# Will this change to a Trainium2 kernel pass its check?

The kernel runs 3 model parts in a row (fnetl, yuan, dsdec) on the 8 cores of one Trainium2 chip. It is written with Tile and Bass and kept as a source tree under src/, which a build step joins into one file. The check builds it, runs it in the instruction-level simulator with the race detector on, and compares the outputs with a reference. The source before the change passes.

## The change

~~~diff
--- a/src/common/layout.py
+++ b/src/common/layout.py
@@ -1,19 +1,11 @@
 from src.common.stream import Load
-NAMES = {"": "yuan", "3": "dsdec"}
-EARLY = 3
 def cols(block):
     return slice(128 * block, 128 * block + 128)
-def load(kit, place, name, pieces=1, columns=slice(None)):
+def load(kit, place, name, pieces=1):
     a, src = kit.arena[place], kit.ins[name]
     blocks = src.shape[0] // 128
-    whole, step = src[:, columns].rearrange("(k p) f -> p k f", k=blocks), blocks // pieces
+    whole, step = src[:, :].rearrange("(k p) f -> p k f", k=blocks), blocks // pieces
     return [Load(place, a, a[:, i : i + step, :], whole[:, i : i + step, :]) for i in range(0, blocks, step)]
-def gate_up_loads(kit, layer, early, pieces):
-    columns, half = (slice(0, 128 * EARLY), "A") if early else (slice(128 * EARLY, None), "B")
-    gate = load(kit, f"WG{half}{layer}", f"{NAMES[layer]}_w_gate", pieces, columns)
-    up = load(kit, f"WU{half}{layer}", f"{NAMES[layer]}_w_up", pieces, columns)
-    return [one for pair in zip(gate, up) for one in pair]
-def gate_up(kit, layer, which, k, first, count):
-    half, start = ("A", 0) if first < 128 * EARLY else ("B", 128 * EARLY)
-    return kit.arena[f"{which}{half}{layer}"][:, k, first - start : first - start + count]
+def paired(first, second):
+    return [one for pair in zip(first, second) for one in pair]
 
--- a/src/common/plan.py
+++ b/src/common/plan.py
@@ -60,17 +60,15 @@
     "X1B1": ("W2", 4480, (128, 4, 80), bf),
     "VB": ("W7", 0, (128, 8, 80), bf),
     "Y0T": ("W8", 0, (128, 8, 80), bf),
-    "Y0G": ("B", 8192, (80, 8, 1024), bf),
+    "Y0G": ("C", 0, (80, 8, 1024), bf),
     "SUM0": ("H", 2048, (128, 8, 320), bf),
     "SUM1": ("H", 7168, (128, 8, 320), bf),
     "OUT0": ("OUT", 0, (128, 8, 320), bf),
     "OUT1": ("OUT", 5120, (128, 8, 320), bf),
     "IN0": ("IN", 0, (128, 8, 320), bf),
     "IN1": ("IN", 5120, (128, 8, 320), bf),
-    "WGA": ("A", 0, (128, 16, 384), bf),
-    "WUA": ("A", 12288, (128, 16, 384), bf),
-    "WGB": ("A", 24576, (128, 16, 304), bf),
-    "WUB": ("A", 34304, (128, 16, 304), bf),
+    "WG": ("A", 0, (128, 16, 688), bf),
+    "WU": ("A", 22016, (128, 16, 688), bf),
     "WQ": ("B", 0, (128, 16, 256), bf),
     "WK": ("B", 8192, (128, 16, 256), bf),
     "WV": ("B", 16384, (128, 16, 256), bf),
@@ -105,10 +103,8 @@
     "XM": ("W11", 0, (128, 16, 24), bf),
     "P240": ("W7", 0, (128, 8, 24), bf),
     "P241": ("W7", 384, (128, 8, 24), bf),
-    "WGA3": ("A", 0, (128, 16, 384), bf),
-    "WUA3": ("A", 12288, (128, 16, 384), bf),
-    "WGB3": ("A", 24576, (128, 16, 300), bf),
-    "WUB3": ("A", 34304, (128, 16, 300), bf),
+    "WG3": ("A", 0, (128, 16, 684), bf),
+    "WU3": ("A", 21888, (128, 16, 684), bf),
     "LATT0": ("B", 0, (128, 4, 1024), bf),
     "LATT1": ("B", 8192, (128, 4, 1024), bf),
     "LATT2": ("B", 16384, (128, 4, 1024), bf),
--- a/src/dsdec/loads.py
+++ b/src/dsdec/loads.py
@@ -20,7 +20,7 @@
     out.append(Load("GCR", a["GCR"], a["GCR"][:, :], ins["dsdec_g_c"][:].unsqueeze(0).to_broadcast([3, 512])))
     src = ins["dsdec_w_o"]
     out += [Load("WO3", a["WO3"], a["WO3"][:, h, :], src[128 * h : 128 * h + 128, :]) for h in range(2)]
-    out += layout.gate_up_loads(kit, "3", True, 2) + layout.gate_up_loads(kit, "3", False, 2)
+    out += layout.paired(layout.load(kit, "WG3", "dsdec_w_gate", 4), layout.load(kit, "WU3", "dsdec_w_up", 4))
     wd, src = a["WDN"], ins["dsdec_w_down"]
     out += [Load("WD3", wd, wd[:, k, :], src[128 * k : 128 * k + 128, :]) for k in range(5)]
     return out + [Load("WD3", wd, wd[: HID - 640, 5, :], src[640:HID, :])]
--- a/src/dsdec/stage_cache.py
+++ b/src/dsdec/stage_cache.py
@@ -3,7 +3,8 @@
 from src.common.layout import cols
 from src.dsdec.config import KC, MINE, TILES
 ALU, BF = mybir.AluOpType, mybir.dt.bfloat16
-def turn_tiles(kit, banks, jobs):
+FED_AFTER = 4
+def turn_tiles(kit, banks, jobs, feed=None):
     nc, a, pe = kit.nc, kit.arena, kit.pe
     left = []
     for n, (dst, tiles, rows) in enumerate(jobs):
@@ -17,11 +18,13 @@
         line, engine = (kit.dve, nc.vector) if n % 2 else (kit.act, nc.scalar)
         copy = nc.vector.tensor_copy if n % 2 else nc.scalar.copy
         pe.hold(engine, pe.tick(ins))
+        if feed and n == FED_AFTER:
+            kit.stream.feed(feed, after=(pe, pe.n))
         left.append((line, line.tick(copy(dst, out))))
 def turn_first(kit):
     a, pe, act, dve = kit.arena, kit.pe, kit.act, kit.dve
     with kit.section("dsdec_turn") as s:
-        turn_tiles(kit, range(7), sequence_jobs(kit, 0))
+        turn_tiles(kit, range(7), sequence_jobs(kit, 0), feed=24.6)
         s.last()
         s.ends(pe, *a.get("LAT0", "ROT0", "CB"))
         s.ends(act, *a.get("LATT0", "ROTT0"))
@@ -30,7 +33,6 @@
 def run(kit):
     nc, a, pe, act, dve = kit.nc, kit.arena, kit.pe, kit.act, kit.dve
     with kit.section("dsdec_prepare") as s:
-        kit.stream.feed(12.3, after=(kit.pool, kit.pool.tick(nc.gpsimd.nop())))
         nc.vector.memset(a["QP"][:], 0.0)
         turn = nc.vector.tensor_scalar_mul(a["M3"][:64, 64:128], a["CB"][:64, TURN_D : TURN_D + 64], a["TURN3"][:64, 1:2])
         dve.tick(turn)
@@ -38,7 +40,7 @@
         m3, cos = a["M3"][:64, 0:64], a["TURN3"][:64, 0:1]
         dve.tick(nc.vector.scalar_tensor_tensor(m3, a["CB"][:64, IDENT : IDENT + 64], cos, a["M3"][:64, 64:128], ALU.mult, ALU.add))
         jobs = [(a["WUKT"][:, h, :], [a["WUK"][:, k, 128 * h : 128 * h + 128] for k in range(KC)], 128) for h in range(2)]
-        turn_tiles(kit, range(8), sum((sequence_jobs(kit, b) for b in range(1, MINE)), jobs))
+        turn_tiles(kit, range(8), sum((sequence_jobs(kit, b) for b in range(1, MINE)), jobs), feed=10.8)
         s.last()
         s.ends(pe, *a.get("WUK", "LAT1", "ROT1", "LAT2", "ROT2", "CB"))
         s.ends(act, *a.get("WUKT", "LATT1", "ROTT1", "LATT2", "ROTT2"))
--- a/src/dsdec/stage_ffn.py
+++ b/src/dsdec/stage_ffn.py
@@ -1,6 +1,6 @@
 from concourse import mybir
 from src.common import norm
-from src.common.layout import cols, gate_up
+from src.common.layout import cols
 from src.dsdec import small_norm
 from src.dsdec.config import B, FT, KD
 ACTF, MULT = mybir.ActivationFunctionType, mybir.AluOpType.mult
@@ -21,11 +21,10 @@
         tail, full = FT[5][1], []
         for m, (first, count) in enumerate(FT):
             at = 64 if count == tail else 0
-            outs = (gates[m // 3][:count, m % 3, :], "WG"), (ups[m // 3][at : at + count, m % 3, :], "WU")
+            outs = (gates[m // 3][:count, m % 3, :], "WG3"), (ups[m // 3][at : at + count, m % 3, :], "WU3")
             for k in range(KD):
-                for out, which in outs:
-                    w = gate_up(kit, "3", which, k, first, count)
-                    ins = nc.tensor.matmul(out, w, a["H3T"][:, k, :], start=k == 0, stop=k == KD - 1)
+                for out, name in outs:
+                    ins = nc.tensor.matmul(out, a[name][:, k, first : first + count], a["H3T"][:, k, :], start=k == 0, stop=k == KD - 1)
             if m == 0:
                 known, rate = small_norm.rate(kit, x4, a.bank(5, B))
                 nc.scalar.preload_act_table(ACTF.Silu)
@@ -60,7 +59,7 @@
             line.tick(copy(a[f"FS{part}"][:], out))
             s.ends(line, a[f"FS{part}"])
         s.last()
-        s.ends(pe, *a.get("X3T", "GO", "CB", "SQ3", "ONES_B", "WGA3", "WUA3", "WGB3", "WUB3", "HID3", "WDN"))
+        s.ends(pe, *a.get("X3T", "GO", "CB", "SQ3", "ONES_B", "WG3", "WU3", "HID3", "WDN"))
         s.ends(act, *a.get("SQ3", "LNR", "EPS", "SG3", "GT3"))
         s.ends(dve, *a.get("X4", "H3T", "LNR", "VECB", "SG3", "GT3", "HID3"))
         s.ends_all(pe, act, dve)
--- a/src/fnetl/stage_norm.py
+++ b/src/fnetl/stage_norm.py
@@ -9,7 +9,6 @@
         residual = [a["X1R"][:, 4 * h : 4 * h + 4, :].rearrange("p m t -> p (m t)") for h in range(2)]
         for part in range(2):
             fold.start(kit, part, residual[part])
-        kit.warm(s, 3, 3.6)
         full = [fold.receive(kit, s, part, part) for part in range(2)]
         sums = [a.bank(6, 80), a.bank(7, 80)]
         count, rate = norm.centered(kit, full, [a.bank(0, 320), a.bank(1, 320)], sums, vec(kit, "fnetl_g_b0"))
--- a/src/schedule.py
+++ b/src/schedule.py
@@ -43,16 +43,17 @@
 def yuan(kit):
     nc, a, exchange, send = kit.nc, kit.arena, kit.exchange, kit.exchange.send
     send(gather(flat(a["ZR"]), a["GZ"][:]), gather(a["LNZ"][:, 40:80], a["RATEZ"][:]))
-    stage_attention.run(kit)
+    with exchange.over(a["Y0G"], rooted=True):
+        stage_attention.run(kit)
+        send(to_root(a["Y0R"][:80, :], a["Y0G"][:], lambda r: a["Y0G"][:, r, :]))
     with exchange.over(*a.get("SUM0", "SUM1", "IN0", "IN1", "RATE")):
         scatter_parts(kit)
         yuan_norm.run(kit)
         exchange.start(*halves(kit, "H2T"), gather(a["LNR"][:, 80:120], a["RATE"][:]))
         stage_cache.turn_first(kit)
         exchange.arrive(block=True)
+    store(kit, kit.outs[0][:, :], a["Y0G"][:], nc.gpsimd)
     yuan_ffn.run(kit)
-    send(to_root(a["Y0R"][:80, :], a["Y0G"][:], lambda r: a["Y0G"][:, r, :]))
-    store(kit, kit.outs[0][:, :], a["Y0G"][:], nc.gpsimd)
     last_rows = [gather(flat(a[f"P24{part}"]), a[f"GX{part}"][:]) for part in range(2)]
     rows = [scatter(a[f"OUT{part}"][:], a[f"IN{part}"][:]) for part in range(2)]
     send(*(x for pair in zip(last_rows, rows) for x in pair))
--- a/src/yuan/attend.py
+++ b/src/yuan/attend.py
@@ -128,7 +128,8 @@
     turned = heads[1].turned_leave(full, dve, nc.vector)
     pe.hold(nc.scalar, mixed)
     act.hold(nc.tensor, act.tick(nc.scalar.copy(a["MIX"][:, 0, :], a.bank(MIXED[0], T))))
-    kit.stream.hold(nc.tensor, "WO")
+    pe.hold(nc.gpsimd, mixed)
+    kit.pool.tick(nc.gpsimd.nop())
     for m in range(AHEAD // 2):
         output(0, m)
     dve.hold(nc.tensor, turned)
--- a/src/yuan/loads.py
+++ b/src/yuan/loads.py
@@ -13,7 +13,8 @@
     for place, name in (("WK", "yuan_w_k"), ("WQ", "yuan_w_q"), ("WV", "yuan_w_v")):
         out += layout.load(kit, place, name)
     out += angles(kit) + layout.load(kit, "WO", "yuan_w_o")
-    out += layout.gate_up_loads(kit, "", True, 2) + dsdec_loads.sequence(kit, 0) + layout.gate_up_loads(kit, "", False, 2)
+    out += layout.paired(layout.load(kit, "WG", "yuan_w_gate", 4), layout.load(kit, "WU", "yuan_w_up", 4))
+    out += dsdec_loads.sequence(kit, 0)
     wd, src = kit.arena["WDN"], kit.ins["yuan_w_down"]
     out += [Load("WDN", wd, wd[:, k, :], src[128 * k : 128 * k + 128, :]) for k in range(5)]
     return out + [Load("WDN", wd, wd[at : at + HID - 640, 5, :], src[640:HID, :]) for at in (0, 64)]
--- a/src/yuan/prepare.py
+++ b/src/yuan/prepare.py
@@ -22,6 +22,8 @@
 def turn_angles(kit, banks):
     nc, a, pe, dve = kit.nc, kit.arena, kit.pe, kit.dve
     with kit.section("yuan_angles") as s:
+        kit.warm(s, 7, 3.6)
+        kit.stream.feed(19, after=(pe, pe.n))
         turned = []
         for c, bank in enumerate(banks):
             out = a.bank(bank, 320)
--- a/src/yuan/stage_ffn.py
+++ b/src/yuan/stage_ffn.py
@@ -1,6 +1,6 @@
 from concourse import mybir
 from src.common import evacuate, norm
-from src.common.layout import EARLY, cols, gate_up
+from src.common.layout import cols
 from src.yuan.config import FT, KD, LATE, ROWS, T
 SILU, MULT = mybir.ActivationFunctionType.Silu, mybir.AluOpType.mult
 BANKS = ((0, 1), (2, 3), (4, 5), (6, 7))
@@ -17,21 +17,19 @@
         def products(m, part):
             first, count = FT[m]
             for k in range(KD // 2):
-                for out, which in zip(outputs(m), ("WG", "WU")):
+                for out, name in zip(outputs(m), ("WG", "WU")):
                     ins = nc.tensor.matmul(
-                        out, gate_up(kit, "", which, KD // 2 * part + k, first, count), parts[part][:, :, k, :],
+                        out, a[name][:, KD // 2 * part + k, first : first + count], parts[part][:, :, k, :],
                         start=part == 0 and k == 0, stop=part == 1 and k == KD // 2 - 1,
                     )
             return ins
-        kit.stream.feed(until="WO3", after=(kit.pool, kit.pool.tick(nc.gpsimd.nop())))
-        for m in range(EARLY):
-            products(m, 0)
+        for m in range(4):
+            ins = products(m, 0)
+            if m == 0:
+                kit.stream.feed(until="WO3", after=(pe, pe.tick(ins)))
         for m, (first, count) in enumerate(FT):
             if m >= 4:
                 dve.hold(nc.tensor, made[m - 4])
-            if m == EARLY:
-                kit.stream.hold(nc.tensor, "WGB", "WUB")
-            if m >= EARLY:
                 products(m, 0)
             full = pe.tick(products(m, 1))
             (gate, up), scaled, gated = outputs(m), a["GT"][:count, m % 2], a["SG"][:count, m % 2, :]
@@ -47,7 +45,8 @@
             made.append(dve.tick(nc.vector.tensor_tensor(a["HID"][:count, m, :], gated, scaled[:, 1, :], MULT)))
         s.ends(act, a["GT"])
         s.ends(dve, *a.get("GT", "RATE"))
-        s.ends(pe, *a.get("IN0", "IN1", "WGA", "WUA", "WGB", "WUB"))
+        s.ends(pe, *a.get("IN0", "IN1", "WG", "WU"))
+        kit.stream.feed(10.8, after=(pe, full))
         nc.scalar.preload_act_table_set(norm.TABLES)
         def product(blocks, outs):
             for m, out in zip(blocks, outs):
~~~

## Review

The diff moves tile Y0G from place B at 8192 to place C at 0 and rebuilds WG and WU in place A. This look follows from that hunk of src/common/plan.py: which other tiles lie in C, and which bytes does Y0G share with them?

~~~text
$ cat -n src/common/plan.py | sed -n '1,80p'
1	from concourse import mybir
2	bf, f32 = mybir.dt.bfloat16, mybir.dt.float32
3	REGIONS = {
4	    "K": 7552,
5	    "A": 44032,
6	    "B": 32768,
7	    "C": 24576,
8	    "D": 16384,
9	    "F": 27648,
10	    "H": 12288,
11	    "OUT": 10240,
12	    "IN": 10240,
13	    "W1": 2560,
14	    "W2": 6144,
15	    "W6": 4864,
16	    "W7": 1280,
17	    "W8": 1280,
18	    "W9": 1664,
19	    "W11": 4096,
20	    "W12": 768,
21	    "W13": 2304,
22	}
23	PLACES = {
24	    "CB": ("K", 0, (128, 640), bf),
25	    "ONES_B": ("K", 1280, (128, 128), bf),
26	    "IDF": ("K", 1536, (128, 128), f32),
27	    "VECB": ("K", 2048, (128, 108), bf),
28	    "YGA": ("K", 2272, (128, 16), f32),
29	    "EPS": ("K", 2336, (128, 1), f32),
30	    "TURN3": ("K", 2368, (128, 2), bf),
31	    "COS2": ("K", 2400, (128, 320), bf),
32	    "SIN2": ("K", 3040, (128, 320), bf),
33	    "M3": ("K", 3680, (128, 128), bf),
34	    "STAT": ("K", 4064, (128, 64), f32),
35	    "LNR": ("K", 4320, (128, 160), f32),
36	    "GCR": ("K", 4960, (3, 512), bf),
37	    "QP": ("K", 5984, (128, 5, 3, 32), bf),
38	    "MASK": ("K", 7488, (128, 1), f32),
39	    "ZERO": ("K", 6976, (128, 256), bf),
40	    "X": ("A", 0, (128, 5, 1024), bf),
41	    "CD": ("A", 10240, (128, 8, 1024), bf),
42	    "SD": ("A", 26624, (128, 8, 1024), bf),
43	    "CT": ("C", 0, (128, 2, 640), bf),
44	    "X1R": ("C", 0, (128, 8, 80), f32),
45	    "CTT": ("C", 2560, (128, 5, 160), bf),
46	    "PT": ("C", 4160, (128, 8, 2, 80), bf),
47	    "XO": ("C", 6720, (128, 1024), bf),
48	    "TABF": ("C", 8768, (128, 512), f32),
49	    "VECR": ("C", 10816, (128, 128), bf),
50	    "CSN": ("C", 11584, (80, 2, 4, 64), bf),
51	    "Y0R": ("W11", 2048, (128, 1024), bf),
52	    "H1": ("C", 15360, (128, 4, 640), bf),
53	    "WU1": ("D", 0, (128, 8, 512), bf),
54	    "WD1": ("D", 8192, (128, 4, 1024), bf),
55	    "FOLD": ("H", 0, (128, 4, 256), bf),
56	    "VS": ("W1", 0, (128, 8, 80), f32),
57	    "CV": ("W2", 0, (128, 8, 80), f32),
58	    "SQ": ("W2", 2560, (128, 8, 80), bf),
59	    "X1B0": ("W2", 3840, (128, 4, 80), bf),
60	    "X1B1": ("W2", 4480, (128, 4, 80), bf),
61	    "VB": ("W7", 0, (128, 8, 80), bf),
62	    "Y0T": ("W8", 0, (128, 8, 80), bf),
63	    "Y0G": ("B", 8192, (80, 8, 1024), bf),
64	    "SUM0": ("H", 2048, (128, 8, 320), bf),
65	    "SUM1": ("H", 7168, (128, 8, 320), bf),
66	    "OUT0": ("OUT", 0, (128, 8, 320), bf),
67	    "OUT1": ("OUT", 5120, (128, 8, 320), bf),
68	    "IN0": ("IN", 0, (128, 8, 320), bf),
69	    "IN1": ("IN", 5120, (128, 8, 320), bf),
70	    "WGA": ("A", 0, (128, 16, 384), bf),
71	    "WUA": ("A", 12288, (128, 16, 384), bf),
72	    "WGB": ("A", 24576, (128, 16, 304), bf),
73	    "WUB": ("A", 34304, (128, 16, 304), bf),
74	    "WQ": ("B", 0, (128, 16, 256), bf),
75	    "WK": ("B", 8192, (128, 16, 256), bf),
76	    "WV": ("B", 16384, (128, 16, 256), bf),
77	    "WO": ("B", 24576, (128, 2, 2048), bf),
78	    "WDN": ("C", 0, (128, 6, 2048), bf),
79	    "ZR": ("W12", 0, (128, 8, 40), bf),
80	    "LNZ": ("K", 4960, (128, 80), f32),
~~~

Line 63 gives Y0G 8 x 1024 elements of bf, two bytes each (as the offsets of CD and SD in lines 41 and 42 show), so in C it would lie at 0 to 16383 and share bytes with, among others, WDN (line 78), X1R, CTT, PT and XO (lines 44 to 47). This look, following the hunk at line 105, asks: what else lies in places A, B and C in the rest of the table?

~~~text
$ cat -n src/common/plan.py | sed -n '81,150p'
81	    "RATEZ": ("W9", 0, (128, 8, 40), f32),
82	    "CRS": ("W1", 0, (128, 2, 320), f32),
83	    "GZ": ("IN", 0, (128, 8, 320), bf),
84	    "GZC": ("IN", 5120, (128, 8, 320), bf),
85	    "PTT": ("D", 0, (128, 2, 3, 320), bf),
86	    "V": ("D", 3840, (128, 3, 256), bf),
87	    "P": ("D", 5376, (128, 2, 3, 320), bf),
88	    "QK": ("D", 9216, (128, 4, 320), bf),
89	    "AB": ("D", 11776, (128, 2, 2, 320), bf),
90	    "MIX": ("D", 14336, (128, 2, 320), bf),
91	    "X2": ("W1", 0, (128, 16, 40), f32),
92	    "GT": ("W2", 0, (128, 2, 2, 320), bf),
93	    "RATE": ("W7", 0, (128, 8, 40), f32),
94	    "SQ2": ("W2", 2560, (128, 16, 40), bf),
95	    "H2T0": ("W2", 3840, (128, 8, 40), bf),
96	    "H2T1": ("W2", 4480, (128, 8, 40), bf),
97	    "HID": ("W6", 0, (128, 6, 320), bf),
98	    "SG": ("W9", 0, (128, 2, 320), bf),
99	    "Y1T0": ("W8", 0, (128, 8, 40), bf),
100	    "Y1T1": ("W8", 640, (128, 8, 40), bf),
101	    "Y1G0": ("D", 0, (40, 8, 1024), bf),
102	    "Y1G1": ("B", 0, (40, 8, 1024), bf),
103	    "Y1R0": ("W11", 0, (128, 1024), bf),
104	    "Y1R1": ("W11", 2048, (128, 1024), bf),
105	    "XM": ("W11", 0, (128, 16, 24), bf),
106	    "P240": ("W7", 0, (128, 8, 24), bf),
107	    "P241": ("W7", 384, (128, 8, 24), bf),
108	    "WGA3": ("A", 0, (128, 16, 384), bf),
109	    "WUA3": ("A", 12288, (128, 16, 384), bf),
110	    "WGB3": ("A", 24576, (128, 16, 300), bf),
111	    "WUB3": ("A", 34304, (128, 16, 300), bf),
112	    "LATT0": ("B", 0, (128, 4, 1024), bf),
113	    "LATT1": ("B", 8192, (128, 4, 1024), bf),
114	    "LATT2": ("B", 16384, (128, 4, 1024), bf),
115	    "ROTT0": ("B", 24576, (128, 1024), bf),
116	    "ROTT1": ("B", 26624, (128, 1024), bf),
117	    "ROTT2": ("B", 28672, (128, 1024), bf),
118	    "WQ3": ("D", 0, (128, 16, 384), bf),
119	    "WKV": ("D", 12288, (128, 16, 72), bf),
120	    "LAT0": ("F", 0, (128, 8, 512), bf),
121	    "LAT1": ("F", 8192, (128, 8, 512), bf),
122	    "LAT2": ("F", 16384, (128, 8, 512), bf),
123	    "ROT0": ("F", 24576, (128, 8, 64), bf),
124	    "ROT1": ("F", 25600, (128, 8, 64), bf),
125	    "ROT2": ("F", 26624, (128, 8, 64), bf),
126	    "WUK": ("H", 0, (128, 4, 256), bf),
127	    "WUV": ("H", 2048, (128, 4, 256), bf),
128	    "WUKT": ("B", 30720, (128, 2, 512), bf),
129	    "WO3": ("H", 4096, (128, 2, 2048), bf),
130	    "GX0": ("W2", 0, (128, 8, 192), bf),
131	    "GX1": ("W2", 3072, (128, 8, 192), bf),
132	    "X3T": ("W12", 0, (128, 16, 24), bf),
133	    "GO": ("OUT", 0, (128, 8, 384), bf),
134	    "X4": ("W1", 0, (128, 16, 24), f32),
135	    "DR": ("W2", 0, (128, 576), f32),
136	    "SQ3": ("W2", 2560, (128, 16, 24), bf),
137	    "H3T": ("W2", 3840, (128, 16, 24), bf),
138	    "PR": ("W6", 0, (128, 1040), bf),
139	    "PRT": ("W6", 2080, (128, 9, 96), bf),
140	    "CTX": ("W6", 3808, (128, 512), bf),
141	    "OS": ("W7", 0, (128, 16, 24), bf),
142	    "Y2T": ("W8", 0, (128, 16, 24), bf),
143	    "SG3": ("W9", 0, (128, 6, 24), bf),
144	    "GT3": ("W2", 0, (128, 2, 6, 24), f32),
145	    "FS0": ("W9", 576, (128, 8, 24), bf),
146	    "FS1": ("W9", 960, (128, 8, 24), bf),
147	    "HID3": ("W9", 1344, (128, 6, 24), bf),
148	    "Y2R0": ("W11", 0, (128, 1024), bf),
149	    "Y2R1": ("W11", 2048, (128, 1024), bf),
150	    "QS": ("OUT", 0, (24, 1224), bf),
~~~

The lines up to 80 showed that WDN and Y0G would overlap in C. This look follows the schedule hunk, which sends and stores Y0G at a new place: in which order do the sections, exchanges and stores stand in src/schedule.py?

~~~text
$ cat -n src/schedule.py | sed -n '1,80p'
1	from concourse import mybir
2	from src.common.exchange import gather, scatter, scatter_rows, scatter_tokens, to_root
3	from src.common.kit import Kit
4	from src.dsdec import config as dsdec_config
5	from src.dsdec import loads as dsdec_loads
6	from src.dsdec import stage_attend, stage_cache, stage_enter, stage_out, stage_queries
7	from src.dsdec import stage_ffn as dsdec_ffn
8	from src.dsdec import stage_finish as dsdec_finish
9	from src.fnetl import config as fnetl_config
10	from src.fnetl import loads as fnetl_loads
11	from src.fnetl import stage_ffn, stage_norm, stage_rows
12	from src.yuan import config as yuan_config
13	from src.yuan import loads as yuan_loads
14	from src.yuan import prepare, stage_attention, stage_finish
15	from src.yuan import stage_ffn as yuan_ffn
16	from src.yuan import stage_norm as yuan_norm
17	def spec():
18	    return {**fnetl_config.SPEC, **yuan_config.SPEC, **dsdec_config.SPEC}
19	def flat(t):
20	    return t[:].rearrange("p m t -> p (m t)")
21	def run(tc, ins, outs):
22	    kit = Kit(tc, ins, outs)
23	    kit.stream.plan(fnetl_loads.plan(kit), yuan_loads.plan(kit), dsdec_loads.plan(kit))
24	    fnetl(kit)
25	    yuan(kit)
26	    dsdec(kit)
27	    assert not kit.stream.pending, kit.stream.pending[0].key
28	def halves(kit, name):
29	    return (gather(flat(kit.arena[f"{name}{part}"]), kit.arena[f"IN{part}"][:]) for part in range(2))
30	def scatter_parts(kit):
31	    kit.exchange.send(*(scatter(kit.arena[f"OUT{part}"][:], kit.arena[f"SUM{part}"][:]) for part in range(2)))
32	def store(kit, out, rows, engine):
33	    out = out.rearrange("(r p) f -> p r f", r=8)
34	    for _ in kit.exchange.on_root([engine.engine]):
35	        engine.dma_start(out, rows)
36	def fnetl(kit):
37	    stage_rows.run(kit, kit.nc.scalar.partition_id())
38	    kit.exchange.send(*halves(kit, "X1B"))
39	    stage_ffn.run(kit)
40	    scatter_parts(kit)
41	    prepare.turn_angles(kit, (4, 5))
42	    stage_norm.run(kit)
43	def yuan(kit):
44	    nc, a, exchange, send = kit.nc, kit.arena, kit.exchange, kit.exchange.send
45	    send(gather(flat(a["ZR"]), a["GZ"][:]), gather(a["LNZ"][:, 40:80], a["RATEZ"][:]))
46	    stage_attention.run(kit)
47	    with exchange.over(*a.get("SUM0", "SUM1", "IN0", "IN1", "RATE")):
48	        scatter_parts(kit)
49	        yuan_norm.run(kit)
50	        exchange.start(*halves(kit, "H2T"), gather(a["LNR"][:, 80:120], a["RATE"][:]))
51	        stage_cache.turn_first(kit)
52	        exchange.arrive(block=True)
53	    yuan_ffn.run(kit)
54	    send(to_root(a["Y0R"][:80, :], a["Y0G"][:], lambda r: a["Y0G"][:, r, :]))
55	    store(kit, kit.outs[0][:, :], a["Y0G"][:], nc.gpsimd)
56	    last_rows = [gather(flat(a[f"P24{part}"]), a[f"GX{part}"][:]) for part in range(2)]
57	    rows = [scatter(a[f"OUT{part}"][:], a[f"IN{part}"][:]) for part in range(2)]
58	    send(*(x for pair in zip(last_rows, rows) for x in pair))
59	def dsdec(kit):
60	    nc, a, send = kit.nc, kit.arena, kit.exchange.send
61	    stage_cache.run(kit)
62	    stage_enter.run(kit)
63	    stage_queries.run(kit)
64	    send(scatter_tokens(a["QS"][:], a["GQ"][:]))
65	    stage_finish.run(kit, 0)
66	    rows = [to_root(a[f"Y1R{h}"][:40, :], a[f"Y1G{h}"][:], lambda r, h=h: a[f"Y1G{h}"][:, r, :]) for h in range(2)]
67	    contexts = [scatter_rows(a["CTX"][32 * b : 32 * b + 16, :], a["GC"][8 * b : 8 * b + 8]) for b in range(3)]
68	    with kit.exchange.over(a["Y1G0"], *(part.dst for part in contexts)):
69	        send(rows[0])
70	        stage_attend.run(kit)
71	        store(kit, kit.outs[1][:, :1024], a["Y1G0"][:], nc.sync)
72	        send(*contexts)
73	    stage_finish.run(kit, 1)
74	    stage_out.run(kit)
75	    send(gather(flat(a["OS"]), a["GO"][:]), rows[1])
76	    store(kit, kit.outs[1][:, 1024:], a["Y1G1"][:], nc.sync)
77	    dsdec_ffn.run(kit)
78	    send(*(to_root(flat(a[f"FS{part}"]), a[f"IN{part}"][:], lambda r, part=part: a[f"IN{part}"][:, r, 0:192]) for part in range(2)))
79	    dsdec_finish.run(kit)
80	    for part in range(2):
~~~

This look follows the diff's calls to kit.stream.feed and the import of Load from src.common.stream: how does feed choose loads, what does after mean, and what does hold wait for?

~~~text
$ cat -n src/common/stream.py | sed -n '1,80p'
1	from collections import namedtuple
2	RING = 12
3	Load = namedtuple("Load", "key target dst src")
4	Ticket = namedtuple("Ticket", "section sem value")
5	def kilobytes(load):
6	    return load.dst.free_nbytes() / 1024
7	class Stream:
8	    def __init__(self, tc):
9	        self.nc = tc.nc
10	        self.sems = [tc.alloc_semaphore(f"stream_{i}") for i in range(RING)]
11	        self.counts = [0] * RING
12	        self.turn = 0
13	        self.section = None
14	        self.pending, self.tickets = [], {}
15	        self.side, self.side_count = tc.alloc_semaphore("stream_side"), 0
16	    def enter(self, section):
17	        self.section, self.counts, self.side_count = section, [0] * RING, 0
18	    def plan(self, *lists):
19	        for loads in lists:
20	            self.pending += loads
21	    def feed(self, size=None, *, until=None, after=None):
22	        if after:
23	            after[0].hold(self.nc.sync, after[1])
24	        if until:
25	            size = sum(map(kilobytes, self.pending[: 1 + max(i for i, x in enumerate(self.pending) if x.key == until)]))
26	        while self.pending and size >= kilobytes(self.pending[0]) - 0.01:
27	            load = self.pending.pop(0)
28	            size -= kilobytes(load)
29	            self.start(load)
30	    def aside(self, engine, loads):
31	        for load in loads:
32	            engine.dma_start(load.dst, load.src).then_inc(self.side, 16)
33	        self.side_count += 16 * len(loads)
34	        for load in loads:
35	            self.section.at(self.side, self.side_count, (load.target,))
36	            self.tickets[load.key] = [Ticket(self.section, self.side, self.side_count)]
37	    def start(self, load):
38	        engine = self.nc.sync
39	        i = self.turn % RING
40	        self.turn += 1
41	        if self.counts[i]:
42	            engine.wait_ge(self.sems[i], self.counts[i])
43	        engine.dma_start(load.dst, load.src).then_inc(self.sems[i], 16)
44	        self.counts[i] += 16
45	        self.section.at(self.sems[i], self.counts[i], (load.target,))
46	        self.tickets.setdefault(load.key, []).append(Ticket(self.section, self.sems[i], self.counts[i]))
47	    def hold(self, engine, *keys):
48	        for ticket in (t for key in keys for t in self.tickets[key]):
49	            if ticket.section is self.section:
50	                engine.wait_ge(ticket.sem, ticket.value)
~~~

In src/common/stream.py, feed pops loads in list order while they fit and hold waits for tickets of the current section (lines 21 to 50). This look follows exchange.over with rooted=True in the schedule hunk: what does over do with its tiles, and who waits for a send to the root?

~~~text
$ cat -n src/common/exchange.py | sed -n '1,80p'
1	from contextlib import contextmanager
2	from typing import NamedTuple
3	from concourse import mybir
4	from concourse.libnrt import PhysicalAddress, get_dma_mask_from_physical, logical_to_physical_core_id
5	CORES = [list(range(8))]
6	ARMS = 128
7	class Part(NamedTuple):
8	    src: object
9	    dst: object
10	    form: dict
11	    slot: object = None
12	def gather(src, dst):
13	    return Part(src, dst, dict(repeat="R p f -> S p R f"))
14	def scatter(src, dst):
15	    return Part(src, dst, dict(rearrange="R p S f -> S p R f"))
16	def scatter_tokens(src, dst):
17	    return Part(src, dst, dict(rearrange="R (S b) c -> S (b R) c"))
18	def scatter_rows(src, dst):
19	    return Part(src, dst, dict(rearrange="R (S h) c -> S R h c"))
20	def to_root(src, dst, slot):
21	    return Part(src, dst, {}, slot)
22	class Exchange:
23	    def __init__(self, tc):
24	        self.tc, self.opened, self.sems, self.under_way = tc, None, [], []
25	    @contextmanager
26	    def over(self, *outs, rooted=False):
27	        outs = [out[:] for out in outs]
28	        with self.tc.collective(replica_groups=CORES, shared_outs=outs, sems=len(outs), alternate_barrier_sems=rooted) as cc:
29	            self.opened, self.sems = cc, list(cc.sems)
30	            yield
31	            assert not self.sems and not self.under_way, f"{len(self.sems)} sends are missing"
32	            self.opened = None
33	    def send(self, *parts):
34	        rooted = [part for part in parts if part.slot]
35	        if not self.opened:
36	            with self.over(*(part.dst for part in parts), rooted=len(rooted) == len(parts)):
37	                return self.send(*parts)
38	        self.start(*(part for part in parts if not part.slot))
39	        self.arrive(block=bool(rooted))
40	        if rooted:
41	            self._to_root([(part, self.sems.pop(0)) for part in rooted])
42	        self.tc.no_sync_barrier()
43	    def start(self, *parts):
44	        for part in parts:
45	            arrived = self.sems.pop(0)
46	            step = self.opened.remote_dma_broadcast_einops(part.dst, part.src, remote_sem=arrived, **part.form)
47	            self.under_way.append((part.dst, arrived, step))
48	        self.tc.no_sync_barrier()
49	    def arrive(self, *, block=False):
50	        for dst, arrived, step in self.under_way:
51	            self.opened.wait_inc(arrived, step, acquire=[dst], block_collective=block)
52	        self.under_way = []
53	    def _to_root(self, parts):
54	        cc = self.opened
55	        for arm in self.tc.SwitchCoreId([mybir.EngineType.Pool], n=ARMS):
56	            rank, root = place_of(arm)
57	            engines = get_dma_mask_from_physical(int(arm), root.phys)
58	            for part, arrived in parts:
59	                cc.remote_dma(part.slot(rank), part.src, remote_sem=arrived, pid=root.pnc, routing_id=root.rid, dma_engine_mask=engines)
60	            if rank == 0:
61	                for part, arrived in parts:
62	                    cc.wait_inc(arrived, sum(masks_to_root(arm)), acquire=[part.dst])
63	    def on_root(self, engines):
64	        for arm in self.tc.SwitchCoreId(engines, n=ARMS):
65	            if place_of(arm)[0] == 0:
66	                yield arm
67	def place_of(arm):
68	    rank = arm.logical % 8
69	    return rank, PhysicalAddress.from_phys(logical_to_physical_core_id(arm.logical - rank, arm.node_id_4))
70	def masks_to_root(arm):
71	    cores = [logical_to_physical_core_id(arm.logical + r, arm.node_id_4) for r in range(8)]
72	    return [get_dma_mask_from_physical(core, int(arm)).bit_count() for core in cores]
~~~

Section order in src/schedule.py is known (lines 36 to 58), but not what a section releases and waits for. This look follows the diff's kit.section, s.ends, s.last and kit.warm: how are kit.section and kit.warm built in src/common/kit.py?

~~~text
$ cat -n src/common/kit.py | sed -n '1,80p'
1	from src.common.arena import Arena
2	from src.common.exchange import Exchange
3	from src.common.lines import Line
4	from src.common.section import Section
5	from src.common.stream import Stream
6	class Kit:
7	    def __init__(self, tc, ins, outs):
8	        self.tc, self.nc, self.ins, self.outs = tc, tc.nc, ins, outs
9	        nc = tc.nc
10	        self.pe = Line(tc, nc.tensor, "pe")
11	        self.act = Line(tc, nc.scalar, "act")
12	        self.dve = Line(tc, nc.vector, "dve")
13	        self.pool = Line(tc, nc.gpsimd, "pool")
14	        self.lines = (self.pe, self.act, self.dve, self.pool)
15	        self.arena = Arena(nc)
16	        self.stream = Stream(tc)
17	        self.exchange = Exchange(tc)
18	    def section(self, name):
19	        return Section(self, name)
20	    def warm(self, s, bank, microseconds):
21	        nc, zero = self.nc, self.arena["ZERO"]
22	        for _ in range(round(microseconds / 0.11)):
23	            ins = nc.tensor.matmul(self.arena.bank(bank, 256), zero[:, :128], zero[:], start=True, stop=True)
24	        self.pe.tick(ins)
25	        s.ends(self.pe, zero)
~~~

Lines 53 to 55 of src/schedule.py send and store Y0G after yuan_ffn.run; the diff places both before it. This look follows the attend.py hunk that drops the hold on WO: which feeds, waits and ends stand around it, and where is Y0R written?

~~~text
$ cat -n src/yuan/attend.py | sed -n '88,160p'
88	    p.turn(0)
89	    p.turn(1)
90	    p.turn_leaves(0, act)
91	    p.turn_leaves(1, act)
92	    p.product(2)
93	    p.product(3)
94	    p.turn(2)
95	    p.turn_leaves(2, act)
96	    dve.hold(nc.tensor, p.by_block)
97	    act.hold(nc.tensor, p.rates_out)
98	    p.values(0)
99	    p.values_leave(0, act)
100	    act.hold(nc.tensor, p.turned[1][1])
101	    dve.hold(nc.tensor, p.products[2])
102	    heads[0].score()
103	    heads[0].maxima()
104	    p.turn(3)
105	    p.turn_leaves(3, dve)
106	    heads[0].exponentials()
107	    act.hold(nc.tensor, p.values_out[0][1])
108	    p.values(1)
109	    p.values_leave(1, act)
110	    act.hold(nc.tensor, p.turned[2][1])
111	    dve.hold(nc.tensor, p.turned[3][1])
112	    heads[1].score()
113	    heads[1].maxima()
114	    heads[1].exponentials()
115	    p.values(2)
116	    s.ends(pe, *a.get("GZC", "WV"))
117	    heads[0].normalise()
118	    p.values_leave(2, dve)
119	    act.hold(nc.tensor, heads[0].raised[0])
120	    full = heads[0].turn()
121	    turned = heads[0].turned_leave(full, act, nc.scalar)
122	    heads[1].normalise()
123	    for line, count in p.values_out:
124	        line.hold(nc.tensor, count)
125	    act.hold(nc.tensor, turned)
126	    mixed = heads[0].mix()
127	    full = heads[1].turn()
128	    turned = heads[1].turned_leave(full, dve, nc.vector)
129	    pe.hold(nc.scalar, mixed)
130	    act.hold(nc.tensor, act.tick(nc.scalar.copy(a["MIX"][:, 0, :], a.bank(MIXED[0], T))))
131	    kit.stream.hold(nc.tensor, "WO")
132	    for m in range(AHEAD // 2):
133	        output(0, m)
134	    dve.hold(nc.tensor, turned)
135	    pe.hold(nc.scalar, heads[1].mix())
136	    for m in range(AHEAD // 2, AHEAD):
137	        output(0, m)
138	    return act.tick(nc.scalar.copy(a["MIX"][:, 1, :], a.bank(MIXED[1], T)))
~~~

Lines 129 to 138 of src/yuan/attend.py showed the hold on WO ahead of output(0, m); Y0R was not written there. This look follows the diff's feeds, the dropped hold and the moved Y0G: where over src are feed, stream.hold, kit.warm, section openings and the uses of Y0R, Y0G, WO and WDN?

~~~text
$ grep -rnE 'stream\.(feed|hold|aside)\(|kit\.warm\(|kit\.section\(|"(Y0R|Y0G|WDN|WO)"' src
src/schedule.py:54:    send(to_root(a["Y0R"][:80, :], a["Y0G"][:], lambda r: a["Y0G"][:, r, :]))
src/schedule.py:55:    store(kit, kit.outs[0][:, :], a["Y0G"][:], nc.gpsimd)
src/common/constants.py:42:    kit.stream.aside(engine, loads + extra)
src/common/constants.py:53:    kit.stream.hold(nc.tensor, "VECR")
src/common/plan.py:51:    "Y0R": ("W11", 2048, (128, 1024), bf),
src/common/plan.py:63:    "Y0G": ("B", 8192, (80, 8, 1024), bf),
src/common/plan.py:77:    "WO": ("B", 24576, (128, 2, 2048), bf),
src/common/plan.py:78:    "WDN": ("C", 0, (128, 6, 2048), bf),
src/fnetl/stage_rows.py:10:    with kit.section("fnetl_rows") as s:
src/fnetl/stage_rows.py:14:        kit.stream.feed(until="WU1")
src/fnetl/stage_ffn.py:50:    kit.stream.hold(nc.tensor, "WD1")
src/fnetl/stage_ffn.py:78:    with kit.section("fnetl_ffn") as s:
src/fnetl/stage_ffn.py:85:        kit.warm(s, BIAS_BANK - 1, 2.4)
src/fnetl/stage_ffn.py:86:        kit.stream.feed(until="CSN", after=(pe, 3))
src/fnetl/stage_norm.py:8:    with kit.section("fnetl_norm") as s:
src/fnetl/stage_norm.py:12:        kit.warm(s, 3, 3.6)
src/fnetl/stage_norm.py:25:        act.tick(nc.scalar.copy(a["Y0R"][:ROWS, :], rows))
src/fnetl/stage_norm.py:26:        s.ends(act, a["Y0R"])
src/dsdec/stage_enter.py:4:    with kit.section("dsdec_enter") as s:
src/dsdec/stage_out.py:6:    with kit.section("dsdec_out") as s:
src/dsdec/stage_cache.py:23:    with kit.section("dsdec_turn") as s:
src/dsdec/stage_cache.py:32:    with kit.section("dsdec_prepare") as s:
src/dsdec/stage_cache.py:33:        kit.stream.feed(12.3, after=(kit.pool, kit.pool.tick(nc.gpsimd.nop())))
src/dsdec/stage_ffn.py:9:    with kit.section("dsdec_ffn") as s:
src/dsdec/stage_ffn.py:12:        kit.warm(s, 4, 3)
src/dsdec/stage_ffn.py:53:                w = a["WDN"][: FT[k][1], k, cols(KD // 2 * part + m)]
src/dsdec/stage_ffn.py:63:        s.ends(pe, *a.get("X3T", "GO", "CB", "SQ3", "ONES_B", "WGA3", "WUA3", "WGB3", "WUB3", "HID3", "WDN"))
src/dsdec/stage_finish.py:6:    with kit.section("dsdec_finish") as s:
src/dsdec/stage_finish.py:7:        kit.warm(s, 4, 2)
src/dsdec/stage_attend.py:95:    with kit.section("dsdec_attend") as s:
src/dsdec/loads.py:24:    wd, src = a["WDN"], ins["dsdec_w_down"]
src/dsdec/stage_queries.py:8:    with kit.section("dsdec_queries") as s:
src/yuan/stage_ffn.py:10:    with kit.section("yuan_ffn") as s:
src/yuan/stage_ffn.py:26:        kit.stream.feed(until="WO3", after=(kit.pool, kit.pool.tick(nc.gpsimd.nop())))
src/yuan/stage_ffn.py:33:                kit.stream.hold(nc.tensor, "WGB", "WUB")
src/yuan/stage_ffn.py:57:                    nc.tensor.matmul(out, a["WDN"][:, k, cols(m)], a["HID"][:, k, :], start=k == 0, stop=False)
src/yuan/stage_ffn.py:61:                nc.tensor.matmul(out, a["WDN"][half, len(FT) - 1, cols(m)], a["HID"][half, len(FT) - 1, :], start=False, stop=False)
src/yuan/stage_ffn.py:73:        kit.stream.hold(nc.tensor, "WDN")
src/yuan/stage_ffn.py:76:        s.ends(pe, *a.get("HID", "WDN", "XM", "CB"))
src/yuan/stage_attention.py:7:    with kit.section("yuan_attention") as s:
(54 lines in all)
~~~

Y0R is written and released in fnetl_norm (src/fnetl/stage_norm.py lines 25 and 26), and WO's hold was not among the 40 of 54 lines printed, so src/yuan is incomplete. This look asks: which feeds, holds, releases and loads stand in src/yuan, and does any line there use X1R, CTT, PT or XO, which share C?

~~~text
$ grep -rnE 'stream\.(feed|hold)|kit\.section|\.ends|"(X1R|CT|CTT|PT|XO|CSN|TABF)"|layout\.|Load\(|Late|LATE|def (run|angles|turn_angles)' src/yuan
src/yuan/config.py:9:LATE = 16
src/yuan/project.py:15:        s.ends(kit.dve, *a.get("GZ", "GZC"))
src/yuan/stage_ffn.py:4:from src.yuan.config import FT, KD, LATE, ROWS, T
src/yuan/stage_ffn.py:8:def run(kit):
src/yuan/stage_ffn.py:10:    with kit.section("yuan_ffn") as s:
src/yuan/stage_ffn.py:26:        kit.stream.feed(until="WO3", after=(kit.pool, kit.pool.tick(nc.gpsimd.nop())))
src/yuan/stage_ffn.py:33:                kit.stream.hold(nc.tensor, "WGB", "WUB")
src/yuan/stage_ffn.py:48:        s.ends(act, a["GT"])
src/yuan/stage_ffn.py:49:        s.ends(dve, *a.get("GT", "RATE"))
src/yuan/stage_ffn.py:50:        s.ends(pe, *a.get("IN0", "IN1", "WGA", "WUA", "WGB", "WUB"))
src/yuan/stage_ffn.py:69:            late = a[f"OUT{part}"][:, 7, :].rearrange("p (m t) -> p m t", m=8)[:, :, LATE:]
src/yuan/stage_ffn.py:71:            s.ends(dve, a[f"P24{part}"])
src/yuan/stage_ffn.py:73:        kit.stream.hold(nc.tensor, "WDN")
src/yuan/stage_ffn.py:76:        s.ends(pe, *a.get("HID", "WDN", "XM", "CB"))
src/yuan/stage_ffn.py:77:        s.ends(act, a["SG"])
src/yuan/stage_ffn.py:78:        s.ends(dve, *a.get("SG", "HID"))
src/yuan/stage_ffn.py:79:        s.ends_all(pe, act, dve)
src/yuan/stage_attention.py:5:def run(kit):
src/yuan/stage_attention.py:7:    with kit.section("yuan_attention") as s:
src/yuan/stage_attention.py:20:        s.ends(pe, *a.get("AB", "QK", "V", "P", "PTT", "MIX", "WO", "CB", "RATEZ", "IDF"))
src/yuan/stage_attention.py:21:        s.ends(act, *a.get("QK", "V", "P", "PTT", "MIX", "STAT"))
src/yuan/stage_attention.py:22:        s.ends(dve, *a.get("AB", "COS2", "SIN2", "RATEZ", "CRS", "QK", "V", "P", "PTT", "STAT"))
src/yuan/stage_attention.py:23:        s.ends_all(pe, act, dve)
src/yuan/enter.py:15:def run(kit, s, rate, total):
src/yuan/enter.py:24:    s.ends(act, a["LNZ"])
src/yuan/stage_finish.py:5:def run(kit, part):
src/yuan/stage_finish.py:7:    with kit.section(f"yuan_finish{part}") as s:
src/yuan/stage_finish.py:11:            kit.stream.feed(until="WD3", after=(kit.pool, sent))
src/yuan/stage_finish.py:21:        s.ends(act, rows_out)
src/yuan/stage_finish.py:23:        s.ends(pe, y, a["CB"])
src/yuan/stage_finish.py:24:        s.ends(dve, y, a["X2"])
src/yuan/stage_finish.py:25:        s.ends_all(pe, act, dve)
src/yuan/prepare.py:15:                kit.stream.hold(nc.scalar, place)
src/yuan/prepare.py:22:def turn_angles(kit, banks):
src/yuan/prepare.py:24:    with kit.section("yuan_angles") as s:
src/yuan/prepare.py:30:                    ins = nc.tensor.matmul(out[half, 80 * i : 80 * i + 80], a["CSN"][:, c, i, :], a["CB"][:80, :80], start=True, stop=True)
src/yuan/prepare.py:36:        s.ends(pe, *a.get("CSN", "CB"))
src/yuan/prepare.py:37:        s.ends(dve, *a.get("COS2", "SIN2"))
src/yuan/prepare.py:38:        s.ends_all(pe, dve)
src/yuan/loads.py:5:def angles(kit):
(62 lines in all)
~~~

Of 62 lines the result printed 40, with no use of X1R, CTT, PT or XO among them, so it did not settle that. Hazards: WDN loads started while Y0G lives, Y0G opening over live C tiles, LAT0 read before its load. This look narrows to the feeds and those tiles: which feeds remain, and who releases the C tiles?

~~~text
$ grep -rnE '\.feed\(|X1R|"(CT|CTT|PT|XO)"|def sequence|Load\("(LAT|ROT|CSN)|f"(LAT|ROT)' src
src/common/plan.py:43:    "CT": ("C", 0, (128, 2, 640), bf),
src/common/plan.py:44:    "X1R": ("C", 0, (128, 8, 80), f32),
src/common/plan.py:45:    "CTT": ("C", 2560, (128, 5, 160), bf),
src/common/plan.py:46:    "PT": ("C", 4160, (128, 8, 2, 80), bf),
src/common/plan.py:47:    "XO": ("C", 6720, (128, 1024), bf),
src/fnetl/stage_rows.py:13:        constants.start_vectors(kit, nc.scalar, [Load("XO", a["XO"], a["XO"][:ROWS, :], own), mask])
src/fnetl/stage_rows.py:14:        kit.stream.feed(until="WU1")
src/fnetl/stage_rows.py:28:        s.ends(pe, *a.get("CB", "CT", "CTT", "X", "XO", "CD", "SD", "PT", "VECR", "VB", "SQ", "ONES_B"))
src/fnetl/stage_rows.py:29:        s.ends(act, *a.get("PT", "VB", "VS", "CV", "SQ", "LNR", "EPS"))
src/fnetl/stage_rows.py:30:        s.ends(dve, *a.get("IDF", "CB", "VECB", "YGA", "ONES_B", "EPS", "ZERO", "CTT", "PT", "VB", "VS", "CV", "LNR"))
src/fnetl/stage_ffn.py:15:    pool.tick(nc.gpsimd.tensor_tensor(a["X1R"][:], a["CV"][:], rate, ALU.mult))
src/fnetl/stage_ffn.py:17:    pool.tick(nc.gpsimd.tensor_tensor(a["X1R"][:], a["X1R"][:], norm.along(both, ROWS), ALU.add))
src/fnetl/stage_ffn.py:80:        s.ends(pool, a["X1R"])
src/fnetl/stage_ffn.py:86:        kit.stream.feed(until="CSN", after=(pe, 3))
src/fnetl/dft.py:8:    ident, ctt, pt = a["CB"], a["CTT"], a["PT"]
src/fnetl/dft.py:15:            ins = nc.tensor.transpose(turned[:, at : at + 80], a["CT"][:80, c, 128 * i : 128 * i + 128], ident[:80, :80])
src/fnetl/dft.py:47:    hold(nc.tensor, "XO")
src/fnetl/dft.py:50:            value(m), a["XO"][:80, cols(m)], ident[:80, :80], start=m % 4 == 0, stop=False, skip_group_check=True
src/fnetl/loads.py:7:    out = [identity] + [Load(f"CT{c}", a["CT"], a["CT"][:80, c, :], ins[name][:, :]) for c, name in enumerate(("fnetl_cos_t", "fnetl_sin_t"))]
src/fnetl/stage_norm.py:9:        residual = [a["X1R"][:, 4 * h : 4 * h + 4, :].rearrange("p m t -> p (m t)") for h in range(2)]
src/fnetl/stage_norm.py:28:        s.ends(pe, *a.get("CB", "IDF", "X1R", "VB", "SQ", "SQ2", "ONES_B", "Y0T"))
src/dsdec/stage_cache.py:33:        kit.stream.feed(12.3, after=(kit.pool, kit.pool.tick(nc.gpsimd.nop())))
src/dsdec/stage_cache.py:47:def sequence_jobs(kit, b):
src/dsdec/stage_cache.py:50:        tiles = [a[f"LAT{b}"][:, t, cols(k)] for t in range(TILES)]
src/dsdec/stage_cache.py:51:        jobs.append((a[f"LATT{b}"][:, k, :], tiles, 128))
src/dsdec/stage_cache.py:52:    return jobs + [(a[f"ROTT{b}"][:64, :], [a[f"ROT{b}"][:, t, :] for t in range(TILES)], 64)]
src/dsdec/stage_attend.py:29:            q, keys = (a["QP"][:, k, b, :], a[f"LATT{b}"][:, k, cols]) if k < KC else (a["QP"][:64, k, b, :], a[f"ROTT{b}"][:64, cols])
src/dsdec/stage_attend.py:88:                p, lat = prt[:, t, 32 * b : 32 * b + 32], a[f"LAT{b}"][:, t, :]
src/dsdec/loads.py:4:def sequence(kit, b):
src/dsdec/loads.py:7:    out = [Load(f"LAT{b}", a[f"LAT{b}"], a[f"LAT{b}"][:, t : t + 4], whole[:, t : t + 4]) for t in (0, 4)]
src/dsdec/loads.py:8:    return out + [Load(f"ROT{b}", a[f"ROT{b}"], a[f"ROT{b}"][:], ins["dsdec_rot_past"][b].rearrange("(p t) c -> p t c", t=TILES))]
src/yuan/stage_ffn.py:26:        kit.stream.feed(until="WO3", after=(kit.pool, kit.pool.tick(nc.gpsimd.nop())))
src/yuan/stage_finish.py:11:            kit.stream.feed(until="WD3", after=(kit.pool, sent))
src/yuan/loads.py:8:        Load("CSN", csn, csn[:, c], kit.ins[name][:, :].rearrange("(i p) e -> p i e", i=4))
src/yuan/attend.py:79:    kit.stream.feed(until="ROT0", after=(kit.pool, kit.pool.tick(nc.gpsimd.nop())))
~~~

src/yuan/attend.py line 79 feeds until ROT0, so LAT0 is started before dsdec_turn; WDN heads the list at feed=24.6 there, ahead of the moved Y0G store. X1R, CTT, PT and XO stop in fnetl. This look follows kit.arena and overlapping C offsets: which bytes do Y0G and WDN take?

~~~text
$ cat -n src/common/arena.py | sed -n '1,80p'
1	from concourse import mybir
2	from src.common.plan import PLACES, REGIONS
3	BANK = 512
4	SIZE = {mybir.dt.bfloat16: 2, mybir.dt.float32: 4}
5	class Arena:
6	    def __init__(self, nc):
7	        self.nc, self.placed = nc, {}
8	        total = sum(REGIONS.values())
9	        nc.alloc_sbuf_tensor("arena", [128, total], mybir.dt.uint8, align_bytes=64)
10	        base = nc.sbuf_base - total
11	        self.start = {}
12	        for name, size in REGIONS.items():
13	            self.start[name] = base
14	            base += size
15	        self.touched = set()
16	        self.used = set()
17	        self.banks = [nc.alloc_psum_tensor(f"bank{i}", [128, BANK], mybir.dt.float32) for i in range(8)]
18	    def __getitem__(self, name):
19	        self.used.add(name)
20	        if name not in self.placed:
21	            region, offset, shape, dtype = PLACES[name]
22	            size = SIZE[dtype]
23	            for n in shape[1:]:
24	                size *= n
25	            assert offset + size <= REGIONS[region], (name, offset + size, REGIONS[region])
26	            self.placed[name] = self.nc.alloc_sbuf_tensor_at(name, list(shape), dtype, offset=self.start[region] + offset)
27	        return self.placed[name]
28	    def get(self, *names):
29	        return [self[name] for name in names]
30	    def bank(self, i, cols, *, rows=128, at=0, dtype=mybir.dt.float32):
31	        self.touched.add(i)
32	        whole = self.banks[i][:]
33	        return (whole if dtype == mybir.dt.float32 else whole.bitcast(dtype))[:rows, at : at + cols]
~~~

src/common/arena.py lines 22 to 24 count bytes: Y0G takes C bytes 0 to 16383, WDN 0 to 24575, and places are fixed. This look follows self.section.at and s.ends into src/common/section.py: where does a section declare its tiles, and does it hold a test for overlapping places?

~~~text
$ cat -n src/common/section.py | sed -n '1,80p'
1	class Section:
2	    def __init__(self, kit, name):
3	        self.kit, self.done = kit, {}
4	        self.guard = kit.tc.tile_critical(name=name, done=self.done)
5	    def __enter__(self):
6	        for line in self.kit.lines:
7	            line.n = 0
8	        self.kit.arena.touched.clear()
9	        self.kit.arena.used.clear()
10	        self.kit.stream.enter(self)
11	        self.guard.__enter__()
12	        return self
13	    def ends(self, line, *tensors):
14	        self.at(line.sem, line.n, tensors)
15	    def ends_all(self, *lines):
16	        for line in lines:
17	            self.ends(line, *(self.kit.arena.banks[i] for i in sorted(self.kit.arena.touched)))
18	    def at(self, sem, value, tensors):
19	        self.done.setdefault((sem, value), []).extend(t[:] for t in tensors)
20	    def last(self):
21	        for line in self.kit.lines:
22	            if line.n:
23	                line.chain()
24	                line.tick(line.engine.nop())
25	                self.at(line.sem, line.n, ())
26	    def __exit__(self, *exc):
27	        listed = {t.name for tensors in self.done.values() for t in tensors}
28	        missing = {name for name in self.kit.arena.used if self.kit.arena.placed[name].name not in listed}
29	        assert exc[0] or not missing, f"done= leaves out {sorted(missing)}: the section would drain"
30	        for line in self.kit.lines:
31	            assert exc[0] or not line.n or (line.sem, line.n) in self.done, "last() is missing"
32	        return self.guard.__exit__(*exc)
~~~

src/common/section.py declares tiles per section through tile_critical with done; it holds no test for overlapping places, and Tile's own handling in lib was not read. Plan and feeds put WDN over Y0G between the send and the store. The check is to answer: is the store's read of Y0G reported as a read of another tensor's bytes?

## Verdict

1. The change moves Y0G to C at byte 0, sends it after yuan_attention, and stores it after the exchange block, so after stage_cache.turn_first.
2. Before, Y0G lay in B and its send and store followed yuan_ffn, on bytes apart from WDN.
3. Bytes: src/common/arena.py lines 22 to 24 count bytes. Y0G is 8 x 1024 x 2 = 16384, so 0 to 16383; WDN (src/common/plan.py line 78) is 6 x 2048 x 2 = 24576, so it covers Y0G.
4. Feeds: src/yuan/attend.py line 79 feeds until ROT0. Next in the plan is WDN, in loads of 2048 x 2 bytes = 4 KB. The new feed=24.6 in turn_first starts six of them, blocks 0 to 3 included.
5. The store comes later in source order than the feed of WDN, so nothing printed keeps Y0G until it. The store on the root then reads weights as Y0G. This weighs most and should come out as a bad read.
6. Closed: LAT0 and ROT0 are started at line 79, before turn_first. Outside src/common/plan.py, XO, CTT and PT appear in fnetl alone by the grep; X1R is last listed in src/fnetl/stage_norm.py, before Y0G opens.
7. Open: Tile's order of barriers with alternate_barrier_sems, bank 7 of the warm-up, and the effect of removing the hold on WO were not followed further; they weigh less.

Forecast: bad read.

## The check

~~~text
tile_stack_fnetl_yuan_dsdec.py: 41 modules, 1882 lines
E   concourse.bass_interp.WorkerFailure: Worker process crashed during simulation: 1 (exit code 1)
E   Worker 1 raised RuntimeError: Attempt to read data for sbuf tensor timed_kernel/Y0G_1097 (id: 75) accessed memory that's potentially conflicting with
E     - timed_kernel/WDN_111 (debug: Some(OpDebugInfo(OpDebugInfoData { op_name: None, tensorizer_id: None, filename: Some("tile_stack_fnetl_yuan_dsdec.py"), lineno: Some(259), bass_funcname: Some("common_arena__Arena.__getitem__"), kernel_name: Some("test_tile_stack_fnetl_yuan_dsdec:timed_kernel"), 
E    [len(self.mem_ids) = 138]
E   caused by RuntimeError: in instruction I-1788: OpDebugInfo(OpDebugInfoData { op_name: None, tensorizer_id: None, filename: Some("tile_stack_fnetl_yuan_dsdec.py"), lineno: Some(1828), bass_funcname: Some("schedule__store"), kernel_name: Some("test_tile_stack_fnetl_yuan_dsdec:timed_kernel"), 
1 failed
~~~

## Finding the cause

The run answered yes: schedule__store read Y0G where WDN lies, as step 5 of the verdict said. The cure turns on where the store may stand before turn_first. This look asks which workers and instructions check.log names, so that a second fault is not missed.

~~~text
$ grep -rnE 'raised|caused by|potentially|RaceCondition|SemaphoreRace|waiting for' check.log
33:RuntimeError: Attempt to read data for sbuf tensor timed_kernel/Y0G_1097 (id: 75) accessed memory that's potentially conflicting with
50:E   Worker 1 raised RuntimeError: Attempt to read data for sbuf tensor timed_kernel/Y0G_1097 (id: 75) accessed memory that's potentially conflicting with
53:E   caused by RuntimeError: in instruction I-1788: OpDebugInfo(OpDebugInfoData { op_name: None, tensorizer_id: None, filename: Some("tile_stack_fnetl_yuan_dsdec.py"), lineno: Some(1828), bass_funcname: Some("schedule__store"), kernel_name: Some("test_tile_stack_fnetl_yuan_dsdec:tim
~~~

check.log names worker 1 alone, at the store, with WDN as the other tensor. The store could stand between exchange.start and turn_first or earlier. This look asks where lib/concourse/tile.py defines the open collective, wait_inc, remote sends and SwitchCoreId, whose rules decide which place is allowed.

~~~text
$ grep -rnE 'def (collective|wait_inc|SwitchCoreId|no_sync_barrier|remote_dma|remote_dma_broadcast_einops|tile_critical)|block_collective|alternate_barrier_sems' lib/concourse/tile.py
(library or docs, not printed)
~~~

The grep pointed in lib/concourse/tile.py to the collective's rules near lines 607 to 716 and to wait_inc from line 727. This look takes the first: which instructions inside an open collective does Tile hold for arrivals?

~~~text
$ cat -n lib/concourse/tile.py | sed -n '598,677p'
(library or docs, not printed)
~~~

The earlier grep also placed wait_inc at line 727 of lib/concourse/tile.py. This look asks which later instructions a wait without block_collective holds.

~~~text
$ cat -n lib/concourse/tile.py | sed -n '727,806p'
(library or docs, not printed)
~~~

By the docstring of wait_inc in lib/concourse/tile.py, what the same core later reads or writes in a buffer named in acquire= is held until the arrivals. The question is whether a store traced before turn_first, so that WDN follows it, lets the check pass.

The message names a read of Y0G by schedule__store on worker 1, the root, over bytes last written through WDN. The change moved Y0G to C at byte 0 (16384 bytes), under WDN (C 0 to 24575). Its feed=24.6 in turn_first comes after the feed until ROT0 in src/yuan/attend.py line 79, so it starts WDN loads of 4 KB each, six in all. The changed src/schedule.py stores Y0G only after the block that holds turn_first. In the source the store thus follows the feed that fills its bytes with weights. The late store line in src/schedule.py, combined with that feed and place, set it off. Moving the store before turn_first puts its read ahead of that feed in the source.

~~~diff
--- a/src/schedule.py
+++ b/src/schedule.py
@@ -48,11 +48,11 @@
         send(to_root(a["Y0R"][:80, :], a["Y0G"][:], lambda r: a["Y0G"][:, r, :]))
     with exchange.over(*a.get("SUM0", "SUM1", "IN0", "IN1", "RATE")):
         scatter_parts(kit)
+        store(kit, kit.outs[0][:, :], a["Y0G"][:], nc.gpsimd)
         yuan_norm.run(kit)
         exchange.start(*halves(kit, "H2T"), gather(a["LNR"][:, 80:120], a["RATE"][:]))
         stage_cache.turn_first(kit)
         exchange.arrive(block=True)
-    store(kit, kit.outs[0][:, :], a["Y0G"][:], nc.gpsimd)
     yuan_ffn.run(kit)
     last_rows = [gather(flat(a[f"P24{part}"]), a[f"GX{part}"][:]) for part in range(2)]
     rows = [scatter(a[f"OUT{part}"][:], a[f"IN{part}"][:]) for part in range(2)]
~~~

The check will likely pass: the store is traced after Y0G's arrivals are announced and before dsdec_turn, so the WDN loads wait for it. The early send and the early WDN feed stay. A remaining fault could lie in barrier order or in later feeds.

~~~text
tile_stack_fnetl_yuan_dsdec.py: 41 modules, 1882 lines
Relative error of output 0 in the simulator: 2.731e-03
Relative error of output 1 in the simulator: 6.054e-03
Relative error of output 2 in the simulator: 7.227e-03
1 passed
~~~

The fix was run again with one part left out at a time (lines of the changed kernel):
- src/schedule.py:51: needed; without it: E   AssertionError: relative error 1.000000e+00 > 2e-2 in output 0
- src/schedule.py:55: needed; without it: E   concourse.bass_interp.WorkerFailure: Worker process crashed during simulation: 1 (exit code 1)

## Why

The change moves Y0G to region C, bytes 0 to 16383, beneath WDN at C 0 to 24575. In src/schedule.py it stores Y0G only after stage_cache.turn_first, where the new feed=24.6 starts WDN loads. The check stopped worker 1 in schedule__store: its read of Y0G met bytes potentially conflicting with WDN. Moving only the store, to ahead of yuan_norm.run and so of turn_first, passed; keeping the late store as well crashed worker 1 again. The runs varied neither Y0G's place nor the feed, so they do not isolate those contributions.

Where the one store of Y0G stood in the source ahead of the code that next fills its bytes (LATT1 and LATT2 in B before the change, WDN in C after the fix), the check passed; where a store of it stood behind that code, the check failed.

Read before the verdict: src/common/plan.py:1-80, src/common/plan.py:81-150, src/schedule.py:1-80, src/common/stream.py:1-80, src/common/exchange.py:1-80, src/common/kit.py:1-80, src/yuan/attend.py:88-160, src/common/arena.py:1-80, src/common/section.py:1-80.
